# Will this change to a Trainium2 kernel pass its check?

The kernel runs 3 model parts in a row (mamba780, stable3, mt5d) on the 8 cores of one Trainium2 chip. It is written with Tile and Bass and kept as a source tree under src/, which a build step joins into one file. The check builds it, runs it in the instruction-level simulator with the race detector on, and compares the outputs with a reference. The source before the change passes.

## The change

~~~diff
--- a/src/common/stream.py
+++ b/src/common/stream.py
@@ -4,7 +4,7 @@
         self.tc, self.nc = tc, tc.nc
         self.ring = [tc.alloc_semaphore(f"load{i}") for i in range(DEPTH)]
         self.counts, self.issued, self.done = [0] * DEPTH, 0, None
-        self.gentle = False
+        self.flight = DEPTH
     def enter(self, done):
         self.counts, self.done = [0] * DEPTH, done
     def load(self, tensor, out, source):
@@ -12,8 +12,8 @@
         sem = self.ring[slot]
         if self.counts[slot]:
             self.nc.sync.wait_ge(sem, self.counts[slot])
-        before = (self.issued - 1) % DEPTH
-        if self.gentle and self.counts[before]:
+        before = (self.issued - self.flight) % DEPTH
+        if self.flight < DEPTH and self.counts[before]:
             self.nc.sync.wait_ge(self.ring[before], self.counts[before])
         self.nc.sync.dma_start(out=out, in_=source).then_inc(sem, 16)
         self.issued += 1
--- a/src/schedule.py
+++ b/src/schedule.py
@@ -30,10 +30,11 @@
         m_load.weights(g, m, ins, at, at.pid)
         s_load.cache(g, s.k, ins["stable3_k_past"], range(1))
         g.stream.vectors("s_vectors", nc.sync, s_load.vectors(s, ins))
-        s_load.cache(g, s.k, ins["stable3_k_past"], range(1, 7))
+        s_load.cache(g, s.k, ins["stable3_k_past"], range(1, 12))
         switch(g, LOG_EXP)
         at.ready = consts.build(g)
         at.cleared = links.clear(g, m)
+        queries.clear(g, s)
         masks.masks(g, s, at)
         conv.diagonals(g, m, at, range(3, 5), at.early, 7)
         m_norm.norm(g, m, at)
@@ -53,13 +54,13 @@
         switch(g, LOG_EXP)
     x.deal(m.every[:].bitcast(INT32), m.mine[:].bitcast(INT32), "R p S c -> S p R c")
     with g.section("turn a"):
-        turns.turn("ADADADADA")
+        turns.turn("ADADADADADADAD")
     with g.section("mamba out"):
         finish.finish(g, m, at)
     x.gather(m.y0[:], m.y[:], "R p c -> S p R c")
     nc.gpsimd.dma_start(out=by_core(outs[0][:, :]), in_=m.y0[:])
     with g.section("turn b"):
-        turns.turn("DADADADA")
+        turns.turn("ADADADA")
 def stable(g, m, s, t, at, x, ins, outs, turns):
     nc = g.nc
     with g.section("attention"):
@@ -67,46 +68,46 @@
         s_norm.stats(g, s, at, m.y0)
         nc.sync.wait_ge(g.dve.sem, at.arrived)
         weights = s_load.projections(g, s, ins)
-        turns.tickets = dict(enumerate(s_load.cache(g, s.k, ins["stable3_k_past"], range(7, 12)), 7))
+        turns.turn("DA")
         s_norm.norm(g, s, at, m.y0)
-        project.project(g, s, at, range(0, 5), weights)
+        turns.turn("ADA")
+        project.project(g, s, at, range(0, 1), weights)
+        turns.turn("DA")
+        project.project(g, s, at, range(1, 2), weights)
+        turns.turn("DA")
+        project.project(g, s, at, range(2, 5), weights)
         v_loads = s_load.cache(g, s.v, ins["stable3_v_past"], range(8))
         nc.sync.wait_ge(*own)
         nc.sync.wait_ge(g.pe.sem, at.h_read)
         v_loads += s_load.cache(g, s.v, ins["stable3_v_past"], range(8, 11))
         s_load.head_weights(g, s, ins, at.pid)
         v_loads += s_load.cache(g, s.v, ins["stable3_v_past"], range(11, 12))
-        g.stream.gentle = True
+        values.clear(g, s, at)
+        project.turn(g, s, at, 0)
+        queries.queries(g, s, at)
+        scores.scores(g, s, at, turns, 0)
+        scored = [at.scored]
+        project.turn(g, s, at, 1)
+        project.product(g, s, at)
+        softmax.new_scores(g, s, at)
+        scores.rows(g, s, at, 0, scored[0])
+        scores.scores(g, s, at, turns, 1)
+        scored.append(at.scored)
+        scores.scores(g, s, at, turns, 2)
+        softmax.powers(g, s, at, 0)
+        scores.rows(g, s, at, 1, scored[1])
+        softmax.weights(g, s, at, 0)
+        softmax.powers(g, s, at, 1)
+        scores.rows(g, s, at, 2, at.scored)
+        softmax.weights(g, s, at, 1)
+        softmax.powers(g, s, at, 2)
+        softmax.weights(g, s, at, 2)
+        nc.sync.wait_ge(g.pe.sem, at.scored)
+        g.stream.flight = 3
+        t_load.rows(g, ins, "mem", t.mem)
         for names, tiles in ((("w_q", "w_k", "w_v"), (t.wq, t.wk, t.wv)), (("w_ck", "w_cv", "w_cq"), (t.wck, t.wcv, t.wcq))):
             t_load.heads(g, ins, at.pid, names, tiles)
         s_load.rest_weights(g, s, ins, at.pid)
-        values.clear(g, s, at)
-        project.turn(g, s, at, 0)
-        queries.queries(g, s, at)
-        project.turn(g, s, at, 1)
-        project.product(g, s, at)
-        softmax.new_scores(g, s, at)
-        scores.scores(g, s, at, turns, 0)
-        first = at.scored
-        turns.turn("A")
-        scores.rows(g, s, at, 0, first)
-        softmax.powers(g, s, at, 0)
-        turns.turn("DA")
-        scores.scores(g, s, at, turns, 1)
-        second = at.scored
-        softmax.weights(g, s, at, 0)
-        turns.turn("A")
-        scores.rows(g, s, at, 1, second)
-        softmax.powers(g, s, at, 1)
-        turns.turn("AADA")
-        softmax.weights(g, s, at, 1)
-        turns.turn("DADAD")
-        scores.scores(g, s, at, turns, 2)
-        scores.rows(g, s, at, 2, at.scored)
-        softmax.powers(g, s, at, 2)
-        softmax.weights(g, s, at, 2)
-        nc.sync.wait_ge(g.pe.sem, at.scored)
-        t_load.rows(g, ins, "mem", t.mem)
         t_load.out_weights(g, ins, "w_o", t.wo)
         t_load.out_weights(g, ins, "w_co", t.wco)
         for name, tile in (("w_gate", t.wg), ("w_up", t.wu), ("w_down", t.wd)):
@@ -175,7 +176,7 @@
     x.gather(t.last[:], t.y[:], "R p c -> S p R c")
     nc.sync.dma_start(out=by_core(outs[2][:, :]), in_=t.last[:])
 def run(g, m, s, t, x, ins, outs):
-    at = SimpleNamespace(pb={}, st={}, diag={}, powers={})
+    at = SimpleNamespace(pb={}, st={}, diag={}, powers={}, qb={})
     m.g_o = g.vectors.add(ins["mamba780_g_o"])
     t.gains = [g.vectors.add(ins["mt5d_" + name]) for name in ("g_a", "g_c", "g_m")]
     turns = keys.Keys(g, s)
--- a/src/stable3/config.py
+++ b/src/stable3/config.py
@@ -17,6 +17,7 @@
 THIRDS, IN_THIRD = 3, 16
 SPAN = 32 * LOW
 HIDE = -1e30
+PAD = 112
 IN_TILE = 8
 IN_LOAD = 4
 TURNS = IN_TILE * ROW // 1024
--- a/src/stable3/masks.py
+++ b/src/stable3/masks.py
@@ -13,10 +13,7 @@
         one = p.by_head[:, a, :]
         dve.up(nc.vector.tensor_reduce(one, ident.rearrange("p (q a i l) -> p a l q i", q=2, a=2, l=2)[:, a], Axis.XY, Alu.add))
     side = dve.up(nc.vector.tensor_reduce(p.by_side[:], ident.rearrange("p (x l) -> p l x", l=2), Axis.X, Alu.add))
-    filled = pool.up(nc.gpsimd.memset(p.shift[:], 1.0))
-    nc.gpsimd.wait_ge(pool.sem, filled)
-    pool.up(nc.gpsimd.affine_select(p.shift[:], p.shift[:], [[1, 320]], Alu.is_equal, 0.0, base=-128, channel_multiplier=-1))
     pool.up(nc.gpsimd.memset(p.weights[:, :2], -2.0 / c.D))
     pool.up(nc.gpsimd.memset(p.weights[:, 2:], -1.0 / c.D))
-    g.finished(p.by_seq, p.third, p.by_pair, p.by_head, p.by_side, p.shift, p.weights, k.ident32)
+    g.finished(p.by_seq, p.third, p.by_pair, p.by_head, p.by_side, p.weights, k.ident32)
 
--- a/src/stable3/plan.py
+++ b/src/stable3/plan.py
@@ -17,9 +17,8 @@
             ("gb", [128, 2, c.KT], BF16), ("gain", [128, 2, c.KT], F32), ("turn", [c.B, 2, 2 * c.ROT], BF16),
             ("sums", [128, 3], F32), ("weights", [128, 3], F32), ("mean", [128, 1], F32), ("sq", [128, 2], F32), ("var", [128, 1], F32),
             ("log", [128, 1], F32), ("rstd", [128, 1], F32),
-            ("ht", [128, c.KT, c.B], BF16), ("qk", [c.B, 2, c.OWN], BF16), ("straight", [c.B, 2, c.HEADS, 2 * c.ROT], F32), ("swap", [c.B, 2, c.HEADS, 2, c.ROT], F32),
+            ("ht", [128, c.KT, c.B], BF16), ("q", [c.B, c.HEADS, 2 * c.PAD + c.HEAD], BF16), ("k_new", [c.B, c.HEADS, c.HEAD], BF16), ("straight", [c.B, 2, c.HEADS, 2 * c.ROT], F32), ("swap", [c.B, 2, c.HEADS, 2, c.ROT], F32),
             ("v_new", [c.B, c.OWN], BF16), ("s_new", [c.B, c.HEADS], F32),
-            ("qt", [c.HEAD, c.B, c.HEADS], BF16), ("shift", [c.HEAD, 320], BF16),
             ("new", [128, c.THIRDS], F32), ("top", [128, c.THIRDS], F32), ("shift_by", [128, c.THIRDS], F32), ("total", [128, c.THIRDS], F32),
             ("p_new", [128, c.THIRDS], F32), ("inverse", [128, c.THIRDS], F32),
             ("by_seq", [c.B, 2, 16], F32),
@@ -32,7 +31,7 @@
             take(r.rest, name, shape, dtype)
         work = r.third.again()
         for name, shape, dtype in (
-            ("product", [c.B, c.HEADS, c.HEAD], F32), ("s_spread", [c.B, 2, 2, 16, 2], F32), ("qb", [128, 12, c.PAIRS, 2 * c.HEADS], BF16),
+            ("product", [c.B, c.HEADS, c.HEAD], F32), ("s_spread", [c.B, 2, 2, 16, 2], F32), ("qb", [128, 12, c.HEADS, c.B], BF16),
             ("mask", [128, c.LOW, 2, 16], F32), ("st", [128, c.THIRDS, c.SPAN], F32), ("e", [128, c.THIRDS, c.SPAN], BF16), ("p", [128, c.THIRDS, c.SPAN], BF16),
             ("pb", [128, c.THIRDS, c.LOW, c.IN_THIRD, 2 * c.HEADS], BF16), ("p_spread", [128, c.THIRDS, 32], F32),
             ("new_diag", [c.B, c.HEADS, c.B], BF16), ("mix", [c.HEAD, c.HEADS, c.B], BF16),
--- a/src/stable3/project.py
+++ b/src/stable3/project.py
@@ -19,7 +19,7 @@
 def turn(g, p, at, i):
     nc, pe, act, dve = g.nc, g.pe, g.act, g.dve
     ps = g.arena.bank(2 + i)[:c.B, :c.OWN].rearrange("p (h e) -> p h e", h=c.HEADS)
-    out = p.qk[:, i].rearrange("p (h e) -> p h e", h=c.HEADS)
+    out = p.k_new[:] if i else p.q[:, :, c.PAD:c.PAD + c.HEAD]
     nc.vector.wait_ge(pe.sem, at.qkv)
     nc.vector.wait_ge(g.pool.sem, at.sin)
     shape = [c.B, c.HEADS, 2 * c.ROT]
@@ -30,13 +30,13 @@
     plain = dve.up(nc.vector.tensor_copy(out[:, :, 2 * c.ROT:], ps[:, :, 2 * c.ROT:]))
     nc.vector.wait_ge(dve.sem, crossed)
     at.turned = dve.up(nc.vector.tensor_tensor(out[:, :, :2 * c.ROT], p.straight[:, i], p.swap[:, i].rearrange("p h s r -> p h (s r)"), Alu.add))
-    g.finished(p.qk, p.turn, p.straight, p.swap, g.arena.pairs[1])
+    g.finished(p.k_new if i else p.q, p.turn, p.straight, p.swap, g.arena.pairs[1])
 def product(g, p, at):
     nc, pe, act, dve = g.nc, g.pe, g.act, g.dve
     nc.scalar.wait_ge(pe.sem, at.qkv)
     act.up(nc.scalar.copy(p.v_new[:], g.arena.bank(4)[:c.B, :c.OWN]))
     nc.vector.wait_ge(dve.sem, at.turned)
-    both = dve.up(nc.vector.tensor_tensor(p.product[:].rearrange("p h e -> p (h e)"), p.qk[:, 0], p.qk[:, 1], Alu.mult))
+    both = dve.up(nc.vector.tensor_tensor(p.product[:], p.q[:, :, c.PAD:c.PAD + c.HEAD], p.k_new[:], Alu.mult))
     nc.vector.wait_ge(dve.sem, both)
     summed = dve.up(nc.vector.tensor_reduce(p.s_new[:], p.product[:], Axis.X, Alu.add))
     nc.vector.wait_ge(dve.sem, summed)
@@ -44,5 +44,5 @@
     new = p.s_new[:].rearrange("p (a l) -> p a l", a=2).unsqueeze(2).to_broadcast(shape)
     for q in range(2):
         at.s_spread = dve.up(nc.vector.tensor_tensor(p.s_spread[:, q], p.by_seq[:, q].unsqueeze(1).unsqueeze(3).to_broadcast(shape), new, Alu.mult))
-    g.finished(p.v_new, p.qk, p.product, p.s_new, p.s_spread, p.by_seq, g.arena.pairs[2])
+    g.finished(p.v_new, p.q, p.k_new, p.product, p.s_new, p.s_spread, p.by_seq, g.arena.pairs[2])
 
--- a/src/stable3/queries.py
+++ b/src/stable3/queries.py
@@ -1,25 +1,26 @@
 from src.common.arena import BF16
 from src.stable3 import config as c
+ENGINES = "DADDAD"
+def clear(g, p):
+    g.pool.up(g.nc.gpsimd.memset(p.q[:], 0.0))
+    g.finished(p.q)
 def queries(g, p, at):
     nc, k, pe, act, dve = g.nc, g.consts, g.pe, g.act, g.dve
-    ps = g.arena.bank(5, BF16)[:c.HEAD, :c.HEADS * c.B]
+    shifts = [d for _, cut in c.CUTS for d in cut]
+    free = {}
     nc.tensor.wait_ge(dve.sem, at.turned)
-    for h in range(c.HEADS):
-        last = nc.tensor.transpose(ps[:, c.B * h:c.B * h + c.B], p.qk[:, 0, c.HEAD * h:c.HEAD * h + c.HEAD], k.ident[:c.B, :c.B])
-    done = pe.up(last)
-    nc.vector.wait_ge(pe.sem, done)
-    qt = dve.up(nc.vector.tensor_copy(p.qt[:], ps.rearrange("p (h b) -> p b h", h=c.HEADS)))
-    nc.tensor.wait_ge(dve.sem, qt)
-    free = [None, None]
-    for i, d in enumerate(d for _, cut in c.CUTS for d in cut):
-        side = i % 2
-        out = g.arena.bank(side)[:, :c.HEADS * c.B]
-        if free[side]:
-            nc.tensor.wait_ge(*free[side])
-        done = pe.up(nc.tensor.matmul(out, p.shift[:, 128 + d:256 + d], p.qt[:].rearrange("p b h -> p (b h)"), start=True, stop=True))
-        count, engine, copy = (act, nc.scalar, nc.scalar.copy) if side else (dve, nc.vector, nc.vector.tensor_copy)
+    for i, letter in enumerate(ENGINES):
+        bank = (0, 1, 5)[i % 3]
+        ps = g.arena.bank(bank, BF16)[:, :2 * c.HEADS * c.B]
+        if bank in free:
+            nc.tensor.wait_ge(*free[bank])
+        for j, d in enumerate(shifts[2 * i:2 * i + 2]):
+            for h in range(c.HEADS):
+                first = c.B * (c.HEADS * j + h)
+                last = nc.tensor.transpose(ps[:, first:first + c.B], p.q[:, h, c.PAD + d:c.PAD + d + 128], k.ident[:c.B, :c.B])
+        done = pe.up(last)
+        count, engine, copy = (act, nc.scalar, nc.scalar.copy) if letter == "A" else (dve, nc.vector, nc.vector.tensor_copy)
         engine.wait_ge(pe.sem, done)
-        free[side] = count.sem, count.up(copy(p.qb[:, i].rearrange("p m x -> p (m x)"), out))
-    at.qb = free
-    g.finished(p.qk, p.qt, p.shift, p.qb, k.ident, g.arena.pairs[0], g.arena.pairs[2])
+        free[bank] = at.qb[letter] = count.sem, count.up(copy(p.qb[:, 2 * i:2 * i + 2].rearrange("p i h b -> p (i h b)"), ps))
+    g.finished(p.q, p.qb, k.ident, g.arena.pairs[0], g.arena.pairs[2])
 
--- a/src/stable3/scores.py
+++ b/src/stable3/scores.py
@@ -1,11 +1,11 @@
 from src.stable3 import config as c
 def scores(g, p, at, keys, n):
     nc, pe, dve = g.nc, g.pe, g.dve
-    banks = g.arena.pairs[(1, 0, 1)[n]]
-    for ready in [*at.qb, *keys.turned.values()]:
+    banks = g.arena.pairs[n % 2]
+    for ready in [*at.qb.values(), *keys.turned.values()]:
         nc.tensor.wait_ge(*ready)
     if n == 1:
-        nc.tensor.wait_ge(g.act.sem, at.new)
+        nc.tensor.wait_ge(dve.sem, at.turned)
     elif n == 2:
         nc.tensor.wait_ge(dve.sem, at.st[0])
     for i in range(c.IN_THIRD):
@@ -13,18 +13,18 @@
         tile, done = p.k[pair // c.IN_TILE], 0
         for j, (first, shifts) in enumerate(c.CUTS):
             count, chunk, col = len(shifts), 128 * (5 * (pair % c.IN_TILE) + j), 64 * i + 8 * first
-            last = nc.tensor.matmul(banks[:, col:col + 8 * count], tile[:, chunk:chunk + 128], p.qb[:, done:done + count, pair, :],
+            last = nc.tensor.matmul(banks[:, col:col + 8 * count], tile[:, chunk:chunk + 128], p.qb[:, done:done + count, :, 2 * pair:2 * pair + 2],
                                     start=(i % 8, j) == (0, 0), stop=(i % 8, j) == (7, 4), skip_group_check=True)
             done += count
     at.scored = pe.up(last)
     g.finished(p.qb, *p.k[2 * n:2 * n + 2], banks)
 def rows(g, p, at, n, scored):
     nc, pe, dve = g.nc, g.pe, g.dve
-    banks = g.arena.pairs[(1, 0, 1)[n]]
+    banks = g.arena.pairs[n % 2]
     nc.vector.wait_ge(pe.sem, scored)
     for quarter in range(4):
         quad = slice(32 * quarter, 32 * quarter + 32)
-        src = banks[quad, :].rearrange("p (i s x l) -> p x s i l", s=c.LOW, x=4, l=2)[:, quarter]
+        src = banks[quad, :].rearrange("p (i s a l q) -> p q a s i l", s=c.LOW, a=2, l=2, q=2)[:, quarter // 2, quarter % 2]
         at.st[n] = dve.up(nc.vector.transpose(p.st[quad, n, :], src))
     g.finished(p.st, banks)
 
--- a/src/stable3/softmax.py
+++ b/src/stable3/softmax.py
@@ -4,13 +4,12 @@
 def new_scores(g, p, at):
     nc, pe, act, dve = g.nc, g.pe, g.act, g.dve
     at.mask = dve.up(nc.vector.tensor_scalar(p.mask[:], p.by_side[:].unsqueeze(1).unsqueeze(3).to_broadcast([128, c.LOW, 2, 16]), -c.HIDE, c.HIDE, Alu.mult, Alu.add))
-    ps = g.arena.bank(0)[:, :c.THIRDS]
+    ps = g.arena.bank(6)[:, :c.THIRDS]
     nc.tensor.wait_ge(dve.sem, at.s_spread)
-    nc.tensor.wait_ge(*at.qb[0])
     done = pe.up(nc.tensor.matmul(ps, p.s_spread[:].rearrange("p q a i l -> p (q a i l)"), p.third[:], start=True, stop=True))
     nc.scalar.wait_ge(pe.sem, done)
     at.new = act.up(nc.scalar.copy(p.new[:], ps))
-    g.finished(p.s_spread, p.third, p.new, p.by_side, p.mask, g.arena.pairs[0])
+    g.finished(p.s_spread, p.third, p.new, p.by_side, p.mask, g.arena.pairs[3])
 def powers(g, p, at, n):
     nc, act, dve = g.nc, g.act, g.dve
     one = slice(n, n + 1)
--- a/src/stable3/values.py
+++ b/src/stable3/values.py
@@ -14,12 +14,12 @@
     pairs = p.by_pair[:].rearrange("p i q -> p (i q)").unsqueeze(1).to_broadcast(shape)
     spread = dve.up(nc.vector.tensor_tensor(p.p_spread[:], pairs, p.p_new[:].unsqueeze(2).to_broadcast(shape), Alu.mult))
     nc.tensor.wait_ge(dve.sem, spread)
-    ps = g.arena.bank(1)[:c.B, :c.HEADS]
+    ps = g.arena.bank(6)[:c.B, :c.HEADS]
     done = pe.up(nc.tensor.matmul(ps, p.p_spread[:].rearrange("p n i -> p (n i)"), p.by_head[:].rearrange("p a l -> p (a l)"), start=True, stop=True))
     nc.vector.wait_ge(pe.sem, done)
     shape = [c.B, c.HEADS, c.B]
     at.new_diag = dve.up(nc.vector.tensor_tensor(p.new_diag[:], k.ident32[:c.B, :c.B].unsqueeze(1).to_broadcast(shape), ps.unsqueeze(2).to_broadcast(shape), Alu.mult))
-    g.finished(p.p_spread, p.by_pair, p.p_new, p.by_head, p.new_diag, k.ident32, g.arena.pairs[0])
+    g.finished(p.p_spread, p.by_pair, p.p_new, p.by_head, p.new_diag, k.ident32, g.arena.pairs[3])
 def values(g, p, at, tickets, n):
     nc, pe, dve = g.nc, g.pe, g.dve
     mix = g.arena.bank(5)[:, :c.HEADS * c.B].rearrange("p (h b) -> p b h", h=c.HEADS)
~~~

## Review

No result has been printed yet. The change reorders the key turns, moves the queries to padded transposes, alters the PSUM banks and the load ring. What order does src/schedule.py give the sections before the change, and where do the key turns and the stable loads stand?

~~~text
$ cat -n src/schedule.py | sed -n '1,80p'
1	from types import SimpleNamespace
2	from concourse import mybir
3	import concourse.bass as bass
4	from src.common import consts
5	from src.common.clock import warm
6	from src.common.tables import EXP_TANH, LOG_EXP, switch
7	from src.mamba780 import conv, decay, finish, gate, links, mix
8	from src.mamba780 import load as m_load
9	from src.mamba780 import norm as m_norm
10	from src.mt5d import add_out, cross_attention, forward, own_attention, prepare, source
11	from src.mt5d import load as t_load
12	from src.mt5d import norm as t_norm
13	from src.stable3 import config as sc
14	from src.stable3 import keys, masks, out, project, queries, scores, softmax, values
15	from src.stable3 import load as s_load
16	from src.stable3 import norm as s_norm
17	Engine = mybir.EngineType
18	ORDERED = {Engine.PE, Engine.Activation, Engine.DVE, Engine.Pool}
19	INT32 = mybir.dt.int32
20	def by_core(columns):
21	    return columns.rearrange("t (r c) -> t r c", r=8)
22	def mamba(g, m, s, t, at, x, ins, outs, turns):
23	    nc = g.nc
24	    with g.section("mamba in"):
25	        at.x = g.stream.vectors("m_x", nc.scalar, [(m.x, m.x[:], ins["mamba780_x"][:, :])])
26	        at.early = g.stream.vectors("m_early", nc.scalar, m_load.early(m, ins))
27	        at.rows = g.stream.vectors("rows", nc.scalar, g.vectors.loads)
28	        at.pid = nc.sync.partition_id()
29	        at.late = g.stream.vectors("m_late", nc.sync, m_load.late(m, ins, at.pid))
30	        m_load.weights(g, m, ins, at, at.pid)
31	        s_load.cache(g, s.k, ins["stable3_k_past"], range(1))
32	        g.stream.vectors("s_vectors", nc.sync, s_load.vectors(s, ins))
33	        s_load.cache(g, s.k, ins["stable3_k_past"], range(1, 7))
34	        switch(g, LOG_EXP)
35	        at.ready = consts.build(g)
36	        at.cleared = links.clear(g, m)
37	        masks.masks(g, s, at)
38	        conv.diagonals(g, m, at, range(3, 5), at.early, 7)
39	        m_norm.norm(g, m, at)
40	        decay.steps(g, m, at)
41	        switch(g, EXP_TANH)
42	        conv.diagonals(g, m, at, range(0, 3), at.late, 6)
43	        at.pair = conv.conv(g, m, at, m.w_pair, at.w_pair, (3, 2), (4, 5))
44	        decay.fade(g, m, at)
45	        at.vectors = g.vectors.turn(g, at.rows, 7)
46	        gate.gate(g, m, at)
47	        links.links(g, m, at)
48	        conv.skips(g, m, at)
49	        at.val = conv.conv(g, m, at, m.w_val, at.w_val, (0, 3), (6, 7))
50	        links.weighted(g, m, at)
51	        mix.mix(g, m, at)
52	        mix.parts(g, m, at)
53	        switch(g, LOG_EXP)
54	    x.deal(m.every[:].bitcast(INT32), m.mine[:].bitcast(INT32), "R p S c -> S p R c")
55	    with g.section("turn a"):
56	        turns.turn("ADADADADA")
57	    with g.section("mamba out"):
58	        finish.finish(g, m, at)
59	    x.gather(m.y0[:], m.y[:], "R p c -> S p R c")
60	    nc.gpsimd.dma_start(out=by_core(outs[0][:, :]), in_=m.y0[:])
61	    with g.section("turn b"):
62	        turns.turn("DADADADA")
63	def stable(g, m, s, t, at, x, ins, outs, turns):
64	    nc = g.nc
65	    with g.section("attention"):
66	        own = s_load.residual(g, s, m.y0, nc.gpsimd.partition_id())
67	        s_norm.stats(g, s, at, m.y0)
68	        nc.sync.wait_ge(g.dve.sem, at.arrived)
69	        weights = s_load.projections(g, s, ins)
70	        turns.tickets = dict(enumerate(s_load.cache(g, s.k, ins["stable3_k_past"], range(7, 12)), 7))
71	        s_norm.norm(g, s, at, m.y0)
72	        project.project(g, s, at, range(0, 5), weights)
73	        v_loads = s_load.cache(g, s.v, ins["stable3_v_past"], range(8))
74	        nc.sync.wait_ge(*own)
75	        nc.sync.wait_ge(g.pe.sem, at.h_read)
76	        v_loads += s_load.cache(g, s.v, ins["stable3_v_past"], range(8, 11))
77	        s_load.head_weights(g, s, ins, at.pid)
78	        v_loads += s_load.cache(g, s.v, ins["stable3_v_past"], range(11, 12))
79	        g.stream.gentle = True
80	        for names, tiles in ((("w_q", "w_k", "w_v"), (t.wq, t.wk, t.wv)), (("w_ck", "w_cv", "w_cq"), (t.wck, t.wcv, t.wcq))):
~~~

In src/stable3/keys.py, which engines, banks and tickets does Keys.turn use for each letter, and how does it take turns over?

~~~text
$ cat -n src/stable3/keys.py | sed -n '1,60p'
1	from src.common.arena import BF16
2	from src.common.clock import warm
3	from src.stable3 import config as c
4	class Keys:
5	    def __init__(self, g, p):
6	        self.g, self.p, self.count, self.free, self.turned, self.open = g, p, 0, [None, None], {}, None
7	        self.tickets = {}
8	    def turn(self, engines, warm_bank=None):
9	        g = self.g
10	        nc, pe, act, dve = g.nc, g.pe, g.act, g.dve
11	        if self.open is not g.open:
12	            self.open, self.free, self.turned = g.open, [None, None], {}
13	        start = self.count // c.TURNS
14	        for letter in engines:
15	            tile, at = self.p.k[self.count // c.TURNS], self.count % c.TURNS
16	            flat = tile[:, 1024 * at:1024 * at + 1024]
17	            for load in {0: (2 * (self.count // c.TURNS),), 2: (2 * (self.count // c.TURNS) + 1,)}.get(at, ()):
18	                if load in self.tickets:
19	                    nc.tensor.wait_ge(*self.tickets[load])
20	            side = self.count % 2
21	            ps = g.arena.bank(6 + side, BF16)
22	            if self.free[side]:
23	                nc.tensor.wait_ge(*self.free[side])
24	            for i in range(8):
25	                last = nc.tensor.transpose(ps[:, 128 * i:128 * i + 128], flat[:, 128 * i:128 * i + 128], g.consts.ident[:])
26	            done = pe.up(last)
27	            if warm_bank is not None:
28	                warm(g, warm_bank, 2)
29	            count, engine, copy = (act, nc.scalar, nc.scalar.copy) if letter == "A" else (dve, nc.vector, nc.vector.tensor_copy)
30	            engine.wait_ge(pe.sem, done)
31	            self.free[side] = self.turned[letter] = count.sem, count.up(copy(flat, ps))
32	            self.count += 1
33	        g.finished(g.consts.ident, g.arena.pairs[3], *self.p.k[start:-(-self.count // c.TURNS)])
~~~

Keys.turn alternates banks 6 and 7 by count, waits on tickets only where they exist, and forgets free and turned when g.open changes; turn a and turn b lie in sections of their own. What files and functions in src/common define sections, finished, arena and stream?

~~~text
$ grep -rnE '^def |^class |^    def |^[A-Z_, ]+ = ' src/common
src/common/clock.py:2:COLUMNS = 256
src/common/clock.py:3:def warm(g, bank, count):
src/common/section.py:1:class Count:
src/common/section.py:2:    def __init__(self, tc, name):
src/common/section.py:4:    def up(self, instruction):
src/common/section.py:8:class Program:
src/common/section.py:9:    def __init__(self, tc, arena, consts, vectors, stream):
src/common/section.py:13:    def section(self, name):
src/common/section.py:15:    def finished(self, *tensors):
src/common/section.py:19:class Section:
src/common/section.py:20:    def __init__(self, program, name):
src/common/section.py:23:    def __enter__(self):
src/common/section.py:31:    def __exit__(self, *error):
src/common/arena.py:4:BYTES = {BF16: 2, F32: 4}
src/common/arena.py:5:class Region:
src/common/arena.py:6:    def __init__(self, arena, start, end):
src/common/arena.py:8:    def again(self, skip=0):
src/common/arena.py:10:    def take(self, name, shape, dtype, owner=None):
src/common/arena.py:21:class Arena:
src/common/arena.py:22:    def __init__(self, nc, stack):
src/common/arena.py:29:    def bank(self, i, dtype=F32):
src/common/stream.py:1:DEPTH = 8
src/common/stream.py:2:class Stream:
src/common/stream.py:3:    def __init__(self, tc):
src/common/stream.py:8:    def enter(self, done):
src/common/stream.py:10:    def load(self, tensor, out, source):
src/common/stream.py:23:    def vectors(self, name, engine, loads, *sources):
src/common/tables.py:1:LOG_EXP, EXP_TANH = "natural_log_exp_and_others", "exp_and_others"
src/common/tables.py:2:def switch(g, name):
src/common/consts.py:4:class Consts:
src/common/consts.py:5:    def __init__(self, region):
src/common/consts.py:17:def build(program):
src/common/vectors.py:2:ROWS = 64
src/common/vectors.py:3:class Vectors:
src/common/vectors.py:4:    def __init__(self, region):
src/common/vectors.py:8:    def add(self, source):
src/common/vectors.py:14:    def turn(self, g, ticket, bank):
src/common/memory.py:1:SIZE = 211968
src/common/memory.py:2:SPANS = {
src/common/exchange.py:1:ALL = [list(range(8))]
(46 lines in all)
~~~

The old schedule had tickets for key loads 7 to 11. In src/common/section.py, what does a section do on entry and exit, and what does finished do?

~~~text
$ cat -n src/common/section.py | sed -n '1,60p'
1	class Count:
2	    def __init__(self, tc, name):
3	        self.sem, self.n = tc.alloc_semaphore(name), 0
4	    def up(self, instruction):
5	        instruction.then_inc(self.sem, 1)
6	        self.n += 1
7	        return self.n
8	class Program:
9	    def __init__(self, tc, arena, consts, vectors, stream):
10	        self.tc, self.nc, self.arena, self.consts, self.vectors, self.stream = tc, tc.nc, arena, consts, vectors, stream
11	        self.pe, self.act, self.dve, self.pool = (Count(tc, n) for n in ("pe", "act", "dve", "pool"))
12	        self.open = None
13	    def section(self, name):
14	        return Section(self, name)
15	    def finished(self, *tensors):
16	        for count in (self.pe, self.act, self.dve, self.pool):
17	            if count.n:
18	                self.open.done.setdefault((count.sem, count.n), []).extend(t[:] for t in tensors)
19	class Section:
20	    def __init__(self, program, name):
21	        self.program, self.done = program, {}
22	        self.guard = program.tc.tile_critical(name=name, done=self.done)
23	    def __enter__(self):
24	        p = self.program
25	        for count in (p.pe, p.act, p.dve, p.pool):
26	            count.n = 0
27	        p.open = self
28	        p.stream.enter(self.done)
29	        self.guard.__enter__()
30	        return self
31	    def __exit__(self, *error):
32	        self.program.open = None
33	        return self.guard.__exit__(*error)
~~~

A Section hands done to tile_critical when it is made; its entry sets the counts to 0 and passes done to the stream. In src/common/stream.py, how does load record a ticket, how are the ring's counts reset, and what does the gentle wait look like in the code?

~~~text
$ cat -n src/common/stream.py | sed -n '1,50p'
1	DEPTH = 8
2	class Stream:
3	    def __init__(self, tc):
4	        self.tc, self.nc = tc, tc.nc
5	        self.ring = [tc.alloc_semaphore(f"load{i}") for i in range(DEPTH)]
6	        self.counts, self.issued, self.done = [0] * DEPTH, 0, None
7	        self.gentle = False
8	    def enter(self, done):
9	        self.counts, self.done = [0] * DEPTH, done
10	    def load(self, tensor, out, source):
11	        slot = self.issued % DEPTH
12	        sem = self.ring[slot]
13	        if self.counts[slot]:
14	            self.nc.sync.wait_ge(sem, self.counts[slot])
15	        before = (self.issued - 1) % DEPTH
16	        if self.gentle and self.counts[before]:
17	            self.nc.sync.wait_ge(self.ring[before], self.counts[before])
18	        self.nc.sync.dma_start(out=out, in_=source).then_inc(sem, 16)
19	        self.issued += 1
20	        self.counts[slot] += 16
21	        self.done[(sem, self.counts[slot])] = [tensor[:]]
22	        return sem, self.counts[slot]
23	    def vectors(self, name, engine, loads, *sources):
24	        sem, count = self.tc.alloc_semaphore(name), 16 * len(loads)
25	        for _, out, source in loads:
26	            engine.dma_start(out=out, in_=source).then_inc(sem, 16)
27	        self.done[(sem, count)] = [t[:] for t in {id(t): t for t in [*sources, *(t for t, _, _ in loads)]}.values()]
28	        return sem, count
~~~

The key loads 7 to 11 move into the first section, so what else occupies keys decides. Which plans take tiles from which regions, and who lies in keys?

~~~text
$ grep -rnE 'again\(|take\(|gaps|spare|owner|gentle|\.flight|qk\b|\.shift\b|\.qt\b' src
src/main.py:28:        t = DecoderPlan(arena, s.spare, s.gaps)
src/stable3/queries.py:8:        last = nc.tensor.transpose(ps[:, c.B * h:c.B * h + c.B], p.qk[:, 0, c.HEAD * h:c.HEAD * h + c.HEAD], k.ident[:c.B, :c.B])
src/stable3/queries.py:11:    qt = dve.up(nc.vector.tensor_copy(p.qt[:], ps.rearrange("p (h b) -> p b h", h=c.HEADS)))
src/stable3/queries.py:19:        done = pe.up(nc.tensor.matmul(out, p.shift[:, 128 + d:256 + d], p.qt[:].rearrange("p b h -> p (b h)"), start=True, stop=True))
src/stable3/queries.py:24:    g.finished(p.qk, p.qt, p.shift, p.qb, k.ident, g.arena.pairs[0], g.arena.pairs[2])
src/stable3/masks.py:16:    filled = pool.up(nc.gpsimd.memset(p.shift[:], 1.0))
src/stable3/masks.py:18:    pool.up(nc.gpsimd.affine_select(p.shift[:], p.shift[:], [[1, 320]], Alu.is_equal, 0.0, base=-128, channel_multiplier=-1))
src/stable3/masks.py:21:    g.finished(p.by_seq, p.third, p.by_pair, p.by_head, p.by_side, p.shift, p.weights, k.ident32)
src/stable3/project.py:22:    out = p.qk[:, i].rearrange("p (h e) -> p h e", h=c.HEADS)
src/stable3/project.py:33:    g.finished(p.qk, p.turn, p.straight, p.swap, g.arena.pairs[1])
src/stable3/project.py:39:    both = dve.up(nc.vector.tensor_tensor(p.product[:].rearrange("p h e -> p (h e)"), p.qk[:, 0], p.qk[:, 1], Alu.mult))
src/stable3/project.py:47:    g.finished(p.v_new, p.qk, p.product, p.s_new, p.s_spread, p.by_seq, g.arena.pairs[2])
src/stable3/plan.py:5:        def take(region, name, shape, dtype):
src/stable3/plan.py:6:            tensor = region.take("s_" + name, shape, dtype)
src/stable3/plan.py:8:        keys, values, first, second, third = (x.again() for x in (r.keys, r.values, r.first, r.second, r.third))
src/stable3/plan.py:9:        self.k = [keys.take(f"s_k{i}", [128, c.IN_TILE * c.ROW], BF16) for i in range(c.PAIRS // c.IN_TILE)]
src/stable3/plan.py:10:        self.v = [values.take(f"s_v{i}", [128, c.IN_TILE * c.ROW], BF16) for i in range(c.PAIRS // c.IN_TILE)]
src/stable3/plan.py:11:        self.w = [third.take(f"s_w{i}", [128, 3, c.GROUP, c.OWN], BF16) for i in range(c.KT // c.GROUP)]
src/stable3/plan.py:12:        take(first, "wo_head", [c.HEAD, 32, c.HEAD_OUT], BF16)
src/stable3/plan.py:13:        take(first, "wo_rest", [c.HEAD, 32, c.REST_OUT], BF16)
src/stable3/plan.py:14:        take(r.values.again(49920), "h", [128, c.D], BF16)
src/stable3/plan.py:15:        take(second, "every", [c.HEAD, 32 * c.B + 32], BF16)
src/stable3/plan.py:20:            ("ht", [128, c.KT, c.B], BF16), ("qk", [c.B, 2, c.OWN], BF16), ("straight", [c.B, 2, c.HEADS, 2 * c.ROT], F32), ("swap", [c.B, 2, c.HEADS, 2, c.ROT], F32),
src/stable3/plan.py:32:            take(r.rest, name, shape, dtype)
src/stable3/plan.py:33:        work = r.third.again()
src/stable3/plan.py:41:            take(work, name, shape, dtype)
src/stable3/plan.py:42:        self.spare = work
src/stable3/plan.py:43:        self.gaps = [second, first, r.rest]
src/mamba780/plan.py:6:        work = r.values.again()
src/mamba780/plan.py:7:        def take(region, name, shape, dtype):
src/mamba780/plan.py:8:            tensor = region.take("m_" + name, shape, dtype, self.tensors)
src/mamba780/plan.py:10:        first, second = r.first.again(), r.second.again()
src/mamba780/plan.py:11:        take(first, "w_pair", [128, c.KT, 256], BF16)
src/mamba780/plan.py:12:        take(first, "w_val", [128, c.KT, c.OWN], BF16)
src/mamba780/plan.py:13:        take(first, "w_z", [128, c.KT, c.OWN], BF16)
src/mamba780/plan.py:14:        take(second, "w_o", [128, c.TILES, c.D], BF16)
src/mamba780/plan.py:32:            take(work, name, shape, dtype)
src/mamba780/plan.py:33:        inbox = r.values.again(55040)
src/mamba780/plan.py:34:        take(inbox, "every", [128, 8, c.PART], BF16)
src/mamba780/plan.py:35:        take(inbox, "y0", [128, 8, c.OUT], BF16)
(78 lines in all)
~~~

The Mamba plan takes from values, first and second; the lines shown place nothing of it in keys or third. The stable plan.py puts the weights s_w and the work tiles both in the third region. In src/stable3/project.py, which banks and waits guard the projections that now alternate with the key turns?

~~~text
$ cat -n src/stable3/project.py | sed -n '1,50p'
1	from concourse import mybir
2	from src.stable3 import config as c
3	Act, Alu, Axis = mybir.ActivationFunctionType, mybir.AluOpType, mybir.AxisListType
4	def project(g, p, at, groups, tickets):
5	    nc, pe, act, dve = g.nc, g.pe, g.act, g.dve
6	    if 0 in groups:
7	        nc.tensor.wait_ge(dve.sem, at.ht_dve)
8	        nc.tensor.wait_ge(act.sem, at.ht_act)
9	    for kt in range(c.GROUP * groups.start, c.GROUP * groups.stop):
10	        if kt % c.GROUP == 0:
11	            for ticket in tickets[kt // c.GROUP]:
12	                nc.tensor.wait_ge(*ticket)
13	        tile = p.w[kt // c.GROUP]
14	        for i in range(3):
15	            last = nc.tensor.matmul(g.arena.bank(2 + i)[:c.B, :c.OWN], p.ht[:, kt, :], tile[:, i, kt % c.GROUP, :],
16	                                    start=kt == 0, stop=kt == c.KT - 1)
17	    at.qkv = pe.up(last)
18	    g.finished(p.ht, *p.w[groups.start:groups.stop], *g.arena.pairs[1:3])
19	def turn(g, p, at, i):
20	    nc, pe, act, dve = g.nc, g.pe, g.act, g.dve
21	    ps = g.arena.bank(2 + i)[:c.B, :c.OWN].rearrange("p (h e) -> p h e", h=c.HEADS)
22	    out = p.qk[:, i].rearrange("p (h e) -> p h e", h=c.HEADS)
23	    nc.vector.wait_ge(pe.sem, at.qkv)
24	    nc.vector.wait_ge(g.pool.sem, at.sin)
25	    shape = [c.B, c.HEADS, 2 * c.ROT]
26	    dve.up(nc.vector.tensor_tensor(p.straight[:, i], ps[:, :, :2 * c.ROT], p.turn[:, 0, :].unsqueeze(1).to_broadcast(shape), Alu.mult))
27	    for s in range(2):
28	        sin = p.turn[:, 1, c.ROT * s:c.ROT * (s + 1)].unsqueeze(1).to_broadcast([c.B, c.HEADS, c.ROT])
29	        crossed = dve.up(nc.vector.tensor_tensor(p.swap[:, i, :, s, :], ps[:, :, c.ROT * (1 - s):c.ROT * (2 - s)], sin, Alu.mult))
30	    plain = dve.up(nc.vector.tensor_copy(out[:, :, 2 * c.ROT:], ps[:, :, 2 * c.ROT:]))
31	    nc.vector.wait_ge(dve.sem, crossed)
32	    at.turned = dve.up(nc.vector.tensor_tensor(out[:, :, :2 * c.ROT], p.straight[:, i], p.swap[:, i].rearrange("p h s r -> p h (s r)"), Alu.add))
33	    g.finished(p.qk, p.turn, p.straight, p.swap, g.arena.pairs[1])
34	def product(g, p, at):
35	    nc, pe, act, dve = g.nc, g.pe, g.act, g.dve
36	    nc.scalar.wait_ge(pe.sem, at.qkv)
37	    act.up(nc.scalar.copy(p.v_new[:], g.arena.bank(4)[:c.B, :c.OWN]))
38	    nc.vector.wait_ge(dve.sem, at.turned)
39	    both = dve.up(nc.vector.tensor_tensor(p.product[:].rearrange("p h e -> p (h e)"), p.qk[:, 0], p.qk[:, 1], Alu.mult))
40	    nc.vector.wait_ge(dve.sem, both)
41	    summed = dve.up(nc.vector.tensor_reduce(p.s_new[:], p.product[:], Axis.X, Alu.add))
42	    nc.vector.wait_ge(dve.sem, summed)
43	    shape = [c.B, 2, 16, 2]
44	    new = p.s_new[:].rearrange("p (a l) -> p a l", a=2).unsqueeze(2).to_broadcast(shape)
45	    for q in range(2):
46	        at.s_spread = dve.up(nc.vector.tensor_tensor(p.s_spread[:, q], p.by_seq[:, q].unsqueeze(1).unsqueeze(3).to_broadcast(shape), new, Alu.mult))
47	    g.finished(p.v_new, p.qk, p.product, p.s_new, p.s_spread, p.by_seq, g.arena.pairs[2])
~~~

In src/stable3/norm.py, which banks do stats and norm use before the key turns at banks 6 and 7 and the queries at banks 0, 1 and 5, and which engines release them?

~~~text
$ cat -n src/stable3/norm.py | sed -n '1,60p'
1	from concourse import mybir
2	from src.common.arena import BF16
3	from src.stable3 import config as c
4	Act, Alu, Axis = mybir.ActivationFunctionType, mybir.AluOpType, mybir.AxisListType
5	def stats(g, p, at, y0):
6	    nc, k, act, dve, pool = g.nc, g.consts, g.act, g.dve, g.pool
7	    x = y0[:].rearrange("p r c -> p (r c)")
8	    at.sin = pool.up(nc.gpsimd.tensor_scalar(p.turn[:, 1, :c.ROT], p.turn[:, 1, :c.ROT], -1.0, None, Alu.mult))
9	    at.gain = pool.up(nc.gpsimd.tensor_copy(p.gain[:], p.gb[:]))
10	    sums = at.arrived = dve.up(nc.vector.tensor_reduce(p.sums[:], x.rearrange("p (i c) -> p i c", i=3), Axis.X, Alu.add))
11	    nc.vector.wait_ge(dve.sem, sums)
12	    mean = dve.up(nc.vector.scalar_tensor_tensor(p.sums[:], p.sums[:], 1.0, p.weights[:], Alu.mult, Alu.mult, accum_out=p.mean[:]))
13	    nc.scalar.wait_ge(dve.sem, mean)
14	    for i, span in enumerate((slice(0, c.REPEAT), slice(c.REPEAT, c.INNER))):
15	        squares = act.up(nc.scalar.activation(p.h[:, span], x[:, span], Act.Square, bias=p.mean[:], accum_out=p.sq[:, i:i + 1]))
16	    nc.vector.wait_ge(act.sem, squares)
17	    var = dve.up(nc.vector.scalar_tensor_tensor(p.var[:], p.sq[:, 0:1], 2.0, p.sq[:, 1:2], Alu.mult, Alu.add))
18	    nc.scalar.wait_ge(dve.sem, var)
19	    log = act.up(nc.scalar.activation(p.log[:], p.var[:], Act.Ln, scale=1.0 / c.D, bias=k.eps6[:]))
20	    nc.scalar.wait_ge(act.sem, log)
21	    at.rstd = act.up(nc.scalar.activation(p.rstd[:], p.log[:], Act.Exp, scale=-0.5))
22	    g.finished(y0, p.sums, p.weights, p.mean, p.h, p.sq, p.var, p.log, p.rstd, p.turn, p.gain, p.gb, k.eps6)
23	def norm(g, p, at, y0):
24	    nc, k, pe, act, dve, pool = g.nc, g.consts, g.pe, g.act, g.dve, g.pool
25	    x = y0[:].rearrange("p r c -> p (r c)")
26	    nc.vector.wait_ge(act.sem, at.rstd)
27	    for out, cols in ((slice(0, c.INNER), slice(0, c.INNER)), (slice(c.INNER, c.D), slice(0, c.REPEAT))):
28	        at.h = dve.up(nc.vector.tensor_scalar(p.h[:, out], x[:, cols], p.mean[:], p.rstd[:], Alu.add, Alu.mult))
29	    nc.tensor.wait_ge(dve.sem, at.h)
30	    nc.vector.wait_ge(pool.sem, at.gain)
31	    nc.scalar.wait_ge(pool.sem, at.gain)
32	    for bank, tiles in ((0, range(0, 6)), (1, range(6, 14)), (5, range(14, c.KT))):
33	        ps = g.arena.bank(bank, BF16)
34	        for i, kt in enumerate(tiles):
35	            turned = nc.tensor.transpose(ps[:, 128 * i:128 * i + 128], p.h[:, kt::c.KT], k.ident[:])
36	        at.h_read = pe.up(turned)
37	        (nc.scalar if bank == 1 else nc.vector).wait_ge(pe.sem, at.h_read)
38	        for i, kt in enumerate(tiles):
39	            src, gain, bias = ps[:, 128 * i + 32:128 * i + 128], p.gain[:, 0, kt:kt + 1], p.gain[:, 1, kt:kt + 1]
40	            if bank == 1:
41	                at.ht_act = act.up(nc.scalar.activation(p.ht[:, kt, :], src, Act.Identity, scale=gain, bias=bias))
42	            else:
43	                at.ht_dve = dve.up(nc.vector.tensor_scalar(p.ht[:, kt, :], src, gain, bias, Alu.mult, Alu.add))
44	    g.finished(y0, p.mean, p.h, p.rstd, p.gain, p.ht, k.ident, g.arena.pairs[0], g.arena.pairs[2])
~~~

The softmax and values steps share bank 6 after the change. In src/stable3/softmax.py, which waits stand between powers and weights of each third, and who writes e, p and pb?

~~~text
$ cat -n src/stable3/softmax.py | sed -n '1,60p'
1	from concourse import mybir
2	from src.stable3 import config as c
3	Act, Alu, Axis = mybir.ActivationFunctionType, mybir.AluOpType, mybir.AxisListType
4	def new_scores(g, p, at):
5	    nc, pe, act, dve = g.nc, g.pe, g.act, g.dve
6	    at.mask = dve.up(nc.vector.tensor_scalar(p.mask[:], p.by_side[:].unsqueeze(1).unsqueeze(3).to_broadcast([128, c.LOW, 2, 16]), -c.HIDE, c.HIDE, Alu.mult, Alu.add))
7	    ps = g.arena.bank(0)[:, :c.THIRDS]
8	    nc.tensor.wait_ge(dve.sem, at.s_spread)
9	    nc.tensor.wait_ge(*at.qb[0])
10	    done = pe.up(nc.tensor.matmul(ps, p.s_spread[:].rearrange("p q a i l -> p (q a i l)"), p.third[:], start=True, stop=True))
11	    nc.scalar.wait_ge(pe.sem, done)
12	    at.new = act.up(nc.scalar.copy(p.new[:], ps))
13	    g.finished(p.s_spread, p.third, p.new, p.by_side, p.mask, g.arena.pairs[0])
14	def powers(g, p, at, n):
15	    nc, act, dve = g.nc, g.act, g.dve
16	    one = slice(n, n + 1)
17	    nc.vector.wait_ge(dve.sem, max(at.st[n], at.mask))
18	    nc.vector.wait_ge(act.sem, at.new)
19	    top = dve.up(nc.vector.tensor_tensor_reduce(p.st[:, n, :], p.st[:, n, :], p.mask[:].rearrange("p s l i -> p (s l i)"), 1.0, p.new[:, one],
20	                                                Alu.add, Alu.max, p.top[:, one]))
21	    nc.vector.wait_ge(dve.sem, top)
22	    shift = dve.up(nc.vector.tensor_scalar(p.shift_by[:, one], p.top[:, one], -c.SCALE, None, Alu.mult))
23	    nc.scalar.wait_ge(dve.sem, shift)
24	    act.up(nc.scalar.activation(p.e[:, n, :], p.st[:, n, :], Act.Exp, bias=p.shift_by[:, one], scale=c.SCALE, accum_out=p.total[:, one]))
25	    at.powers[n] = act.up(nc.scalar.activation(p.p_new[:, one], p.new[:, one], Act.Exp, bias=p.shift_by[:, one], scale=c.SCALE))
26	    g.finished(p.top, p.st, p.mask, p.shift_by, p.e, p.total, p.p_new, p.new)
27	def weights(g, p, at, n):
28	    nc, act, dve, pool = g.nc, g.act, g.dve, g.pool
29	    one = slice(n, n + 1)
30	    nc.vector.wait_ge(act.sem, at.powers[n])
31	    total = dve.up(nc.vector.tensor_tensor(p.total[:, one], p.total[:, one], p.p_new[:, one], Alu.add))
32	    nc.vector.wait_ge(dve.sem, total)
33	    inverse = dve.up(nc.vector.reciprocal(p.inverse[:, one], p.total[:, one]))
34	    nc.vector.wait_ge(dve.sem, inverse)
35	    scaled = dve.up(nc.vector.tensor_scalar(p.p[:, n, :], p.e[:, n, :], p.inverse[:, one], None, Alu.mult))
36	    at.p_new = dve.up(nc.vector.tensor_tensor(p.p_new[:, one], p.p_new[:, one], p.inverse[:, one], Alu.mult))
37	    nc.vector.wait_ge(dve.sem, scaled)
38	    nc.vector.wait_ge(pool.sem, at.pb_zero)
39	    for quarter in range(4):
40	        quad = slice(32 * quarter, 32 * quarter + 32)
41	        at.pb[n] = dve.up(nc.vector.transpose(p.pb[quad, n, :, :, 2 * quarter:2 * quarter + 2], p.p[quad, n, :].rearrange("p (s x) -> p s x", s=c.LOW)))
42	    g.finished(p.e, p.total, p.p_new, p.inverse, p.p, p.pb)
~~~

In src/stable3/scores.py, which counts stand before the matmuls and before the transposes, in the source before the change?

~~~text
$ cat -n src/stable3/scores.py | sed -n '1,40p'
1	from src.stable3 import config as c
2	def scores(g, p, at, keys, n):
3	    nc, pe, dve = g.nc, g.pe, g.dve
4	    banks = g.arena.pairs[(1, 0, 1)[n]]
5	    for ready in [*at.qb, *keys.turned.values()]:
6	        nc.tensor.wait_ge(*ready)
7	    if n == 1:
8	        nc.tensor.wait_ge(g.act.sem, at.new)
9	    elif n == 2:
10	        nc.tensor.wait_ge(dve.sem, at.st[0])
11	    for i in range(c.IN_THIRD):
12	        pair = c.IN_THIRD * n + i
13	        tile, done = p.k[pair // c.IN_TILE], 0
14	        for j, (first, shifts) in enumerate(c.CUTS):
15	            count, chunk, col = len(shifts), 128 * (5 * (pair % c.IN_TILE) + j), 64 * i + 8 * first
16	            last = nc.tensor.matmul(banks[:, col:col + 8 * count], tile[:, chunk:chunk + 128], p.qb[:, done:done + count, pair, :],
17	                                    start=(i % 8, j) == (0, 0), stop=(i % 8, j) == (7, 4), skip_group_check=True)
18	            done += count
19	    at.scored = pe.up(last)
20	    g.finished(p.qb, *p.k[2 * n:2 * n + 2], banks)
21	def rows(g, p, at, n, scored):
22	    nc, pe, dve = g.nc, g.pe, g.dve
23	    banks = g.arena.pairs[(1, 0, 1)[n]]
24	    nc.vector.wait_ge(pe.sem, scored)
25	    for quarter in range(4):
26	        quad = slice(32 * quarter, 32 * quarter + 32)
27	        src = banks[quad, :].rearrange("p (i s x l) -> p x s i l", s=c.LOW, x=4, l=2)[:, quarter]
28	        at.st[n] = dve.up(nc.vector.transpose(p.st[quad, n, :], src))
29	    g.finished(p.st, banks)
~~~

Norm releases banks 0 and 5 to DVE and 1 to ACT, and project waits on ht_dve and ht_act before queries reuse them; scores 0 waits on the last copy of each letter. The matmul's moving operand gets three free dimensions (count, 4, 2) and the DVE transpose's source gets a stride of 2 on its last dimension. Open: loads 7 to 11 end in an earlier section, and tile k5 first enters a later section in attention. What do the docs state about done, its semaphores and section entry?

~~~text
$ grep -rnE 'tile_critical|`done`|done=|(three|four|3|4|five).{0,12}(free )?(dims|dimensions)' docs
(library or docs, not printed)
~~~

The grep pointed to docs/trainium-docs/programming-models/02-tile.md, lines 118 to 160, for critical sections; values of done count from the section's entry. What does that page say about the values in done, listed tiles, and semaphores shared by sections?

~~~text
$ cat -n docs/trainium-docs/programming-models/02-tile.md | sed -n '135,168p'
(library or docs, not printed)
~~~

By 02-tile.md line 147, the values in done count from the section's entry, so that a semaphore may be shared by sections. With done=, by line 153, Tile holds later code that needs what the body did with a listed tile until that tile's value is reached. No line read so far limits the new operand views, so that point stays open. Does the changed kernel pass the check?

## Verdict

1. The change loads keys 1 to 11 in mamba in, splits the 30 key turns 14, 7 and 9, builds qb by padded transposes and moves banks.
2. Keys: the Mamba plan lines 6 to 35 take values, first and second, so early loads meet no Mamba tile in keys. Tickets gave the order before; done in stream.py line 21 gives it now.
3. Banks 0, 1, 5: project lines 7 to 8 wait for the norm's readers; queries wait on free; scores 0 waits on both letters of at.qb. Scores 1 waits for the second turned, after the reads of banks 2 and 3; scores 2 waits for st[0].
4. Bank 6: scores 0 waits on PE for both turned letters before new_scores; powers line 18 waits for at.new before new_weights.
5. Third: qb and product are written behind PE counts that follow the projections.
6. Values: the (i s a l q) view returns the old (s i l) order.
7. The ring waits on each slot's current count.
8. Open: a rule on the operand with three free dimensions or the stride-2 transpose source was not found. This weighs most; both are likely legal, so the kernel likely passes.

Forecast: passes.

## The check

~~~text
tile_stack_mamba780_stable3_mt5d.py: 43 modules, 1532 lines
Relative error of output 0 in the simulator: 3.768e-03
Relative error of output 1 in the simulator: 4.822e-03
Relative error of output 2 in the simulator: 7.800e-03
1 passed
~~~

## What the pass rests on

The check passed, with relative errors 3.768e-03, 4.822e-03 and 7.800e-03. The wait of scores 2 on at.st[0] now stands with no key turn between scores 1 and scores 2. Do the library lines show whether the race detector judges by order or by times?

~~~text
$ grep -rnE 'RaceCondition|race.detector|happens.before|vector clock' lib/concourse/bass_interp.py
(library or docs, not printed)
~~~

Which lines does src/stable3/scores.py now hold around the wait of scores 2, and do they occur once?

~~~text
$ cat -n src/stable3/scores.py | sed -n '1,30p'
1	from src.stable3 import config as c
2	def scores(g, p, at, keys, n):
3	    nc, pe, dve = g.nc, g.pe, g.dve
4	    banks = g.arena.pairs[n % 2]
5	    for ready in [*at.qb.values(), *keys.turned.values()]:
6	        nc.tensor.wait_ge(*ready)
7	    if n == 1:
8	        nc.tensor.wait_ge(dve.sem, at.turned)
9	    elif n == 2:
10	        nc.tensor.wait_ge(dve.sem, at.st[0])
11	    for i in range(c.IN_THIRD):
12	        pair = c.IN_THIRD * n + i
13	        tile, done = p.k[pair // c.IN_TILE], 0
14	        for j, (first, shifts) in enumerate(c.CUTS):
15	            count, chunk, col = len(shifts), 128 * (5 * (pair % c.IN_TILE) + j), 64 * i + 8 * first
16	            last = nc.tensor.matmul(banks[:, col:col + 8 * count], tile[:, chunk:chunk + 128], p.qb[:, done:done + count, :, 2 * pair:2 * pair + 2],
17	                                    start=(i % 8, j) == (0, 0), stop=(i % 8, j) == (7, 4), skip_group_check=True)
18	            done += count
19	    at.scored = pe.up(last)
20	    g.finished(p.qb, *p.k[2 * n:2 * n + 2], banks)
21	def rows(g, p, at, n, scored):
22	    nc, pe, dve = g.nc, g.pe, g.dve
23	    banks = g.arena.pairs[n % 2]
24	    nc.vector.wait_ge(pe.sem, scored)
25	    for quarter in range(4):
26	        quad = slice(32 * quarter, 32 * quarter + 32)
27	        src = banks[quad, :].rearrange("p (i s a l q) -> p q a s i l", s=c.LOW, a=2, l=2, q=2)[:, quarter // 2, quarter % 2]
28	        at.st[n] = dve.up(nc.vector.transpose(p.st[quad, n, :], src))
29	    g.finished(p.st, banks)
~~~

The bass_interp.py lines showed replay and clocks in the race detector, without settling whether it judges by order or by times. The scores.py lines 9 to 10 occur once and hold the wait on at.st[0]. Is that wait the sole order between rows 0 and scores 2?

The changed schedule issues scores 2 directly after scores 1, and scores 0 and scores 2 share pairs[0]. The wait on at.st[0] makes PE hold scores 2 until the four DVE transposes of rows 0 have read pairs[0]. Without it, the highest DVE count that PE awaits is at.s_spread in new_scores, which precedes rows 0. The old schedule had key turns with DVE copies in between. Nothing then orders the PE writes after the DVE reads, so the race detector should raise a RaceCondition on pair0.

~~~diff
--- a/src/stable3/scores.py
+++ b/src/stable3/scores.py
@@ -6,8 +6,6 @@
         nc.tensor.wait_ge(*ready)
     if n == 1:
         nc.tensor.wait_ge(dve.sem, at.turned)
-    elif n == 2:
-        nc.tensor.wait_ge(dve.sem, at.st[0])
     for i in range(c.IN_THIRD):
         pair = c.IN_THIRD * n + i
         tile, done = p.k[pair // c.IN_TILE], 0
~~~

Data race: the race detector should raise RaceCondition between a DVE transpose of rows 0 reading pair0 and a PE matmul of scores 2 writing pair0; the build itself should go through.

~~~text
tile_stack_mamba780_stable3_mt5d.py: 43 modules, 1530 lines
E   concourse.bass_interp.WorkerRaceCondition: Worker process crashed during simulation: 1 (exit code 1), 2 (exit code 1), 3 (exit code 1), 4 (exit code 1), 5 (exit code 1), 6 (exit code 1), 7 (exit code 1), 8 (exit code 1)
E   Worker 1 raised bass_rust.PsumBankConflict: PSUM bank conflict (core 0): PE WRITE(pair0) and the earlier DVE READ(pair0) both use PSUM bank 0, partitions 0-31, and nothing orders them: the earlier instruction is DVE instruction #101 and engine PE is only synchronized with DVE instructions through #99. Two engines may not access one 2048-byte PSUM bank within the same 32-partition quadrant at the same time, reads included and whether or not their bytes overlap (here partitions 0-31 on DVE and 0-127 on PE): the bank is one single-ported RAM per partition and the hardware does not arbitrate. On trn2 the NEFF runs to completion and NRT reports TRAINIUM_NC_ERROR_TYPE_PSUM_COLLISION (NRT_EXEC_COMPLETED_WITH_ERR, code 1004), a colliding read can return corrupted data and a colliding Activation or DVE write is mostly dropped; measured for every pairing of a PE write, an Activation read or write and a DVE read or write in one block, clean across quadrants and across banks. Order the two with a semaphore wait, or put them on different banks. (neuron-cc's scheduler fences such pairs, in a p
E   Prior Instruction I-1480 : DVE StreamTranspose wait:S[pe]>=66 out=[dt.float32@timed_kernel/s_st_210_set:[[768, 32], [1, 256]]] in=[dt.float32@pair0_set:[[1024, 32], [8, 8], [64, 16], [2, 2]]]  update:S[dve]++1 layer=timed_kernel
E   Current Instruction I-1573 :  PE Matmult wait:S[act]>=57 out=[dt.float32@pair0_set:[[1024, 128], [1, 16]]] in=[dt.bfloat16@timed_kernel/s_qb_208_set+64:[[4608, 128], [96, 8], [1, 2]], dt.bfloat16@timed_kernel/s_k4_159_set:[[5120, 128], [1, 128]]] start_tensor_calc=True stop_tensor_calc=False tile_size=(128, 128) tile_position=(0, 0)  layer=timed_kernel
E   Prior READ AP: PhysicalAccessPattern(ap=[[1024, 32], [8, 8], [64, 16], [2, 2]], offset=0, dtype=dt.float32, dynamic_ap_info=None, memref='pair0', memsetref='pair0_set', shape_register=None, bass_ap=None)
E   Current WRITE AP: PhysicalAccessPattern(ap=[[1024, 128], [1, 16]], offset=0, dtype=dt.float32, dynamic_ap_info=None, memref='pair0', memsetref='pair0_set', shape_register=None, bass_ap=None)
E   Prior Instruction Traceback:
E     File "test_sim_stack_mamba780_stable3_mt5d.py", line 1161, in test_tile_stack_mamba780_stable3_mt5d
E       _rtest()
E     File "test_sim_stack_mamba780_stable3_mt5d.py", line 867, in test_tile_stack_mamba780_stable3_mt5d
E       _ret = tile_stack_mamba780_stable3_mt5d_kernel(tc, ins, outs)
E     File "src/main.py:33, in tile_stack_mamba780_stable3_mt5d_kernel
E       schedule__run(g, m, s, t, common_exchange__Exchange(cc), ins, outs)
E     File "src/schedule.py:184, in schedule__run
E       src = schedule__stable(g, m, s, t, at, x, ins, outs, turns)
E     File "src/schedule.py:93, in schedule__stable
E       stable3_scores__rows(g, s, at, 0, scored[0])
E     File "src/stable3/scores.py:26, in stable3_scores__rows
E       at.st[n] = dve.up(nc.vector.transpose(p.st[quad, n, :], src))
E   Current Instruction Traceback:
E     File "test_sim_stack_mamba780_stable3_mt5d.py", line 1161, in test_tile_stack_mamba780_stable3_mt5d
E       _rtest()
E     File "test_sim_stack_mamba780_stable3_mt5d.py", line 867, in test_tile_stack_mamba780_stable3_mt5d
E       _ret = tile_stack_mamba780_stable3_mt5d_kernel(tc, ins, outs)
E     File "src/main.py:33, in tile_stack_mamba780_stable3_mt5d_kernel
E       schedule__run(g, m, s, t, common_exchange__Exchange(cc), ins, outs)
E     File "src/schedule.py:184, in schedule__run
E       src = schedule__stable(g, m, s, t, at, x, ins, outs, turns)
E     File "src/schedule.py:96, in schedule__stable
E       stable3_scores__scores(g, s, at, turns, 2)
E     File "src/stable3/scores.py:14, in stable3_scores__scores
E       last = nc.tensor.matmul(banks[:, col:col + 8 * count], tile[:, chunk:chunk + 128], p.qb[:, done:done + count, :, 2 * pair:2 * pair + 2],
E   (The other workers' errors are in this exception's `raised`, and on stderr.)
1 failed
~~~

## Why

In src/stable3/scores.py the changed kernel gives scores 0 and scores 2 the same PSUM tile, pairs[0]. Before its matmuls, scores 2 makes PE wait on dve.sem for at.st[0], the count of the last transpose of rows 0. With that wait the changed kernel passed. With only that wait removed, worker 1 raised PsumBankConflict: a PE write to pair0 by scores 2 was unordered with DVE read #101 of rows 0, PE being synchronized with DVE only through #99. The runs do not isolate the other moved banks, the early key loads, the padded queries or the load ring. In the source before the change and in the version that passed, scores 2 reuses the bank pair of scores 0 behind a wait for rows 0; the changed kernel without that wait failed.

Read before the verdict: src/schedule.py:1-80, src/stable3/keys.py:1-60, src/common/section.py:1-60, src/common/stream.py:1-50, src/stable3/project.py:1-50, src/stable3/norm.py:1-60, src/stable3/softmax.py:1-60, src/stable3/scores.py:1-40, docs/trainium-docs/programming-models/02-tile.md:135-168.
